# Will this change to a Trainium2 kernel pass its check?

The kernel runs 3 model parts in a row (sdxl, openelm, qwen317) on the 8 cores of one Trainium2 chip. It is written with Tile and Bass and kept as a source tree under src/, which a build step joins into one file. The check builds it, runs it in the instruction-level simulator with the race detector on, and compares the outputs with a reference. The source before the change passes.

## The change

~~~diff
--- a/src/common/linear.py
+++ b/src/common/linear.py
@@ -1,5 +1,6 @@
 def chain(nc, out, pairs, first=True):
     pairs = list(pairs)
     for n, (lhsT, rhs) in enumerate(pairs):
-        nc.tensor.matmul(out, lhsT, rhs, start=first and n == 0, stop=n == len(pairs) - 1)
+        made = nc.tensor.matmul(out, lhsT, rhs, start=first and n == 0, stop=n == len(pairs) - 1)
+    return made
 
--- a/src/common/mlp.py
+++ b/src/common/mlp.py
@@ -23,7 +23,4 @@
         chain(k.nc, ps[:], ((lhs(mt), rhs(c, mt)) for mt in range(mts)))
         k.copy(engines[c % len(engines)], out, ps[:])
         yield
-def run(work):
-    for _ in work:
-        pass
 
--- /dev/null
+++ b/src/common/pipeline.py
@@ -0,0 +1,45 @@
+from src.common.core import ALU, P
+from src.common.linear import chain
+class Sems:
+    def __init__(self, k):
+        self.pe, self.act, self.dve = (k.tc.alloc_semaphore(f"pipeline_{n}") for n in ("pe", "act", "dve"))
+def hidden(k, banks, reads, hid, tokens, kts, rhs, weight, mts, act, acts, bias=None):
+    nc, sems, n_mt, depth = k.nc, k.sems, len(mts), len(k.arena.banks[banks])
+    ps = [k.bank(banks, [P, tokens]) for _ in range(depth)]
+    columns = [k.tile("vectors")] if bias else []
+    done = {(sems.pe, 2 * n_mt): reads, (sems.act, n_mt): [*acts, *columns, *ps], (sems.dve, n_mt): [hid, *acts, *columns, *ps]}
+    with k.tc.tile_critical(name="mlp_hidden", done=done):
+        for i in range(2 * n_mt):
+            which, mt = divmod(i, n_mt)
+            bank, cols = ps[i % depth], slice(mts[mt], mts[mt] + P)
+            if i >= depth:
+                last = i - depth
+                nc.tensor.wait_ge(*((sems.act, last + 1) if last < n_mt else (sems.dve, last - n_mt + 1)))
+            chain(nc, bank[:], ((weight(which, n, cols), rhs(n)) for n in range(kts))).then_inc(sems.pe, 1)
+            engine = (nc.scalar, nc.vector)[which]
+            engine.wait_ge(sems.pe, i + 1)
+            if which == 0:
+                kw = {} if bias is None else {"bias": bias[0][:, mt : mt + 1]}
+                nc.scalar.activation(acts[mt][:], bank[:], act, **kw).then_inc(sems.act, 1)
+                continue
+            nc.vector.wait_ge(sems.act, mt + 1)
+            if bias is None:
+                made = nc.vector.tensor_mul(hid[:, mt, :], bank[:], acts[mt][:])
+            else:
+                made = nc.vector.scalar_tensor_tensor(out=hid[:, mt, :], in0=bank[:], scalar=bias[1][:, mt : mt + 1], in1=acts[mt][:], op0=ALU.add, op1=ALU.mult)
+            made.then_inc(sems.dve, 1)
+def down(k, banks, reads, part, outs, lhs, rhs, mts, cols):
+    nc, sems, depth = k.nc, k.sems, len(k.arena.banks[banks])
+    ps = [k.bank(banks, [P, cols]) for _ in range(depth)]
+    half = len(outs) // 2
+    done = {(sems.pe, len(outs)): reads, (sems.act, len(outs) - half): [part, *ps[0::2]], (sems.dve, half): [part, *ps[1::2]]}
+    with k.tc.tile_critical(name="mlp_down", done=done):
+        for c, out in enumerate(outs):
+            bank = ps[c % depth]
+            if c >= depth:
+                nc.tensor.wait_ge((sems.act, sems.dve)[c % 2], (c - depth) // 2 + 1)
+            chain(nc, bank[:], ((lhs(mt), rhs(c, mt)) for mt in range(mts))).then_inc(sems.pe, 1)
+            (nc.scalar, nc.vector)[c % 2].wait_ge(sems.pe, c + 1)
+            copy = (nc.scalar.copy, nc.vector.tensor_copy)[c % 2]
+            copy(out, bank[:]).then_inc((sems.act, sems.dve)[c % 2], 1)
+
--- a/src/openelm/ffn.py
+++ b/src/openelm/ffn.py
@@ -1,15 +1,28 @@
-from src.common import mlp
+from src.common import mlp, pipeline
 from src.common.core import ACT, P
 from src.common.linear import chain
 from src.openelm import config as cfg
-def work(k, half, banks):
+def parts(k, half):
     hT, hid, part = k.tile("o_h2T_all"), k.tile(f"o_hid{half}"), k.tile(f"o_part{half}")
     rhs = lambda n: hT[:, :, 32 * n + 16 * half : 32 * n + 16 * half + 16]
     weight = lambda i, n, cols: k.tile(f"o_w{('gate', 'up')[i]}{n % 4 // 2}")[:, n % 2, n // 4, cols]
     down = lambda c, mt: k.tile(f"o_wdown{c // 2}")[:, mt, cfg.PIECE * (c % 2) : cfg.PIECE * (c % 2 + 1)]
     acts = [k.tile(f"o_act{n}") for n in range(4)]
-    yield from mlp.hidden(k, banks, hid, P, cfg.KT, rhs, weight, cfg.MTS, ACT.Silu, acts)
-    yield from mlp.down(k, banks, [part[:, j, :] for j in range(4)], lambda mt: hid[:, mt, :], down, 4, cfg.PIECE)
+    first = (hid, P, cfg.KT, rhs, weight, cfg.MTS, ACT.Silu, acts)
+    return first, ([part[:, j, :] for j in range(4)], lambda mt: hid[:, mt, :], down, 4, cfg.PIECE)
+def critical(k, half, banks):
+    first, second = parts(k, half)
+    tiles = lambda *names: [k.tile(n) for n in names]
+    pipeline.hidden(k, banks, tiles("o_h2T_all", "o_wgate0", "o_wgate1", "o_wup0", "o_wup1"), *first)
+    pipeline.down(k, banks, tiles(f"o_hid{half}", "o_wdown0", "o_wdown1"), k.tile(f"o_part{half}"), *second)
+    send_parts(k, half)
+def background(k, half, banks):
+    first, second = parts(k, half)
+    yield from mlp.hidden(k, banks, *first)
+    yield from mlp.down(k, banks, *second)
+    send_parts(k, half)
+def send_parts(k, half):
+    part = k.tile(f"o_part{half}")
     k.exchange.scatter(f"o_part_all{half}", part[:], "R (S q) j c -> S (j q) R c", dst=k.tile(f"o_part_all{half}")[0:64, :, :], hold="arrived" if half == 0 else None)
 def total(k, half, group):
     ps, got = k.bank(group, [P, cfg.PIECE]), k.tile(f"o_part_all{half}")
--- a/src/qwen317/ffn.py
+++ b/src/qwen317/ffn.py
@@ -1,4 +1,4 @@
-from src.common import mlp
+from src.common import pipeline
 from src.common.core import ACT, P
 from src.common.linear import chain
 from src.qwen317 import config as cfg
@@ -9,13 +9,11 @@
     hT, hid, part = k.tile("q_hT_all"), k.tile("q_hid"), k.tile("q_part")
     rhs = lambda n: hT[:, :, 16 * n : 16 * n + 16]
     acts = [k.tile(f"q_act{n}") for n in range(6)]
-    work = mlp.hidden(k, "mm", hid, P, cfg.KT, rhs, lambda i, n, cols: weight(k, i, n, cols), cfg.MTS, ACT.Silu, acts)
     meanwhile()
-    mlp.run(work)
-    ps = [k.bank("mm", [P, 512]) for _ in range(4)]
-    for c in range(4):
-        chain(k.nc, ps[c][:], ((hid[:, mt, :], k.tile(f"q_wdown{c // 2}")[:, mt, c % 2 * 512 : c % 2 * 512 + 512]) for mt in range(6)))
-        k.copy("av"[c % 2], part[:, c, :], ps[c][:])
+    reads = [hT, *(k.tile(f"q_w{n}{j}") for n in ("gate", "up") for j in range(6))]
+    pipeline.hidden(k, "mm", reads, hid, P, cfg.KT, rhs, lambda i, n, cols: weight(k, i, n, cols), cfg.MTS, ACT.Silu, acts)
+    down = lambda c, mt: k.tile(f"q_wdown{c // 2}")[:, mt, c % 2 * 512 : c % 2 * 512 + 512]
+    pipeline.down(k, "mm", [hid, k.tile("q_wdown0"), k.tile("q_wdown1")], part, [part[:, c, :] for c in range(4)], lambda mt: hid[:, mt, :], down, len(cfg.MTS), 512)
     src = part[:].rearrange("p c n -> p (c n)").rearrange("p (j n) -> p j n", n=cfg.PIECE)
     k.exchange.scatter("q_part_all", src, "R (S q) j c -> S (j q) R c")
 def finish(k):
--- a/src/schedule.py
+++ b/src/schedule.py
@@ -2,8 +2,8 @@
 from src.common.arena import Arena
 from src.common.core import Core
 from src.common.exchange import Exchange
-from src.common.mlp import run
 from src.common.order import Filler, warm
+from src.common.pipeline import Sems
 from src.common.stages import AT
 from src.common.stream import Stream
 from src.openelm import attn as o_attn
@@ -80,9 +80,7 @@
     k.arena.set_banks(tr=(0, 1), mm=(4, 5, 2, 3), wide=(6,), stat=(7,), warm=(7,))
     y1 = ffn.begin(k, 1, "wide")
     warm(k, 12)
-    run(ffn.hidden(k, 1, "mm"))
-    run(ffn.down(k, 1, "mm"))
-    ffn.send_parts(k, 1)
+    ffn.critical(k, 1, "mm")
     resume(k, "s_red1")
     k.arena.set_banks(tr=(0, 1), mm=(2, 3, 6), bg=(4, 5), wide=(6, 3), acc=(7,), stat=(7,), warm=(7,))
     k.filler.add(ffn.background(k, 0, "bg"))
@@ -111,10 +109,10 @@
     k.exchange.open(["o_part_all0", "o_part_all1", "q_hT_all", "s_part_all0", "s_y_all1"], held=2)
     ffn.send_out(k, 1)
     k.exchange.zero(LAST)
-    run(o_ffn.work(k, 0, "mm"))
+    o_ffn.critical(k, 0, "mm")
     ffn.send_parts(k, 0)
     k.stream.gate(k.exchange.sent)
-    k.filler.add(o_ffn.work(k, 1, "bg"))
+    k.filler.add(o_ffn.background(k, 1, "bg"))
     k.filler.take(8)
     at(k, "o_red0")
     o_ffn.total(k, 0, "wide")
@@ -144,7 +142,7 @@
         k.arena = Arena(sbuf, psum, REGIONS + o_plan.REGIONS + q_plan.REGIONS)
         loads = {**load.weights(k), **o_load.weights(k), **q_load.weights(k)}
         k.stream = Stream(k, [(name, loads[name]) for name in LOADS])
-        k.exchange, k.filler = Exchange(k), Filler()
+        k.exchange, k.filler, k.sems = Exchange(k), Filler(), Sems(k)
         sdxl(k)
         openelm(k)
         qwen(k)
--- a/src/sdxl/ffn.py
+++ b/src/sdxl/ffn.py
@@ -1,4 +1,4 @@
-from src.common import mlp
+from src.common import mlp, pipeline
 from src.common.core import ACT, BF16, P
 from src.common.linear import chain
 from src.common.norms import layer_norm_pair
@@ -22,18 +22,23 @@
         k.nc.vector.tensor_mul(view(tmp[:]), turn[:, :, :, par, :], view(gain))
         k.nc.vector.tensor_add(own[:], tmp[:], bias)
         k.exchange.gather(f"s_h3T_all{par}", own[:].rearrange("p k n -> p (k n)"), "R p c -> S p R c", hold="arrived" if par == 1 else None)
-def hidden(k, par, banks):
+def hidden(k, par):
     hT, hid, bias = k.tile(f"s_h3T_all{par}"), k.tile(f"s_hid{par}"), (column(k, "sdxl_b_gate"), column(k, "sdxl_b_up"))
     rhs = lambda n: hT[:, :, n * 32 : (n + 1) * 32].rearrange("p r (h q) -> p h r q", h=2)
     weight = lambda i, n, cols: k.tile(f"s_w{('gate', 'up')[i]}{n % 2}")[:, n // 2, cols]
     acts = [k.tile(f"s_act{n}") for n in range(5)]
-    yield from mlp.hidden(k, banks, hid, 256, cfg.KT, rhs, weight, range(0, cfg.HID, P), ACT.Gelu_apprx_tanh, acts, bias)
-def down(k, par, banks):
+    return hid, 256, cfg.KT, rhs, weight, range(0, cfg.HID, P), ACT.Gelu_apprx_tanh, acts, bias
+def down(k, par, half):
     hid, part = k.tile(f"s_hid{par}"), k.tile(f"s_part{par}")
+    lhs = lambda mt: hid[:, mt, half * P : (half + 1) * P]
+    rhs = lambda c, mt: k.tile(f"s_wdown{c // 2}")[:, mt, c % 2 * 320 : c % 2 * 320 + 320]
+    return [part[:, j, half, :] for j in range(4)], lhs, rhs, cfg.HT, cfg.QUARTER
+def critical(k, par, banks):
+    tiles = lambda *names: [k.tile(n) for n in names]
+    pipeline.hidden(k, banks, tiles(f"s_h3T_all{par}", "s_wgate0", "s_wgate1", "s_wup0", "s_wup1"), *hidden(k, par))
     for half in range(2):
-        lhs = lambda mt: hid[:, mt, half * P : (half + 1) * P]
-        rhs = lambda c, mt: k.tile(f"s_wdown{c // 2}")[:, mt, c % 2 * 320 : c % 2 * 320 + 320]
-        yield from mlp.down(k, banks, [part[:, j, half, :] for j in range(4)], lhs, rhs, cfg.HT, cfg.QUARTER)
+        pipeline.down(k, banks, tiles(f"s_hid{par}", "s_wdown0", "s_wdown1"), k.tile(f"s_part{par}"), *down(k, par, half))
+    send_parts(k, par)
 def send_parts(k, par):
     part = k.tile(f"s_part{par}")
     k.exchange.scatter(f"s_part_all{par}", part[:].rearrange("p j h c -> p (j h) c"), "R (S q) a c -> S (a q) R c", hold="arrived" if par == 1 else None)
@@ -58,6 +63,7 @@
             at = 32 * j4 + 16 * half
             k.nc.sync.dma_start(out=rows[par, half, :, :, j4 * 320 : (j4 + 1) * 320], in_=every[at : at + 16, :, :])
 def background(k, par, banks):
-    yield from hidden(k, par, banks)
-    yield from down(k, par, banks)
+    yield from mlp.hidden(k, banks, *hidden(k, par))
+    for half in range(2):
+        yield from mlp.down(k, banks, *down(k, par, half))
 
~~~

## Review

The diff replaces tile-scheduled loops by two critical sections whose waits are written by hand and whose done= maps end conditions to tiles. This look starts from the names in the diff: where do the libraries define tile_critical and alloc_semaphore?

~~~text
$ grep -rnE 'tile_critical|alloc_semaphore' lib/concourse
(library or docs, not printed)
~~~

The grep in lib/concourse pointed to tile_rust.pyi, where alloc_semaphore stands at line 734 and tile_critical at line 849. This read of tile_rust.pyi asks what the done map promises: what is waited for on entry, what a condition releases on exit, and whether semaphore values start from zero in a second section that reuses the handle.

~~~text
$ cat -n lib/concourse/tile_rust.pyi | sed -n '845,924p'
(library or docs, not printed)
~~~

Lines 849 to 855 of tile_rust.pyi show that done maps a pair of semaphore and value to a list of APs, and nothing on entry waits, exit release or reset. Since these lines carry no text, this look asks the docs, from the same name tile_critical in the diff: what do they say about done and about counts across sections?

~~~text
$ grep -rnE 'tile_critical|done=|done map' docs
(library or docs, not printed)
~~~

The grep in docs pointed to programming-models/02-tile.md, lines 118 to 160; its excerpts show that the values in done= are counted anew in each section, so one Sems object may serve several sections, and that a tile listed under more than one key counts as free once every one of those values has been reached. This read of those lines asks which engines wait at the entry, what lies outside the map, and what Tile leaves to the kernel.

~~~text
$ cat -n docs/trainium-docs/programming-models/02-tile.md | sed -n '116,166p'
(library or docs, not printed)
~~~

Line 135 of 02-tile.md shows that done= removes the general entry wait and the drain, with exceptions named at lines 159 and 160, and line 157 that Tile offsets the body's wait_ge on a listed semaphore by its count at entry. This read of what follows line 166 asks which duties stay with the kernel inside the body.

~~~text
$ cat -n docs/trainium-docs/programming-models/02-tile.md | sed -n '166,200p'
(library or docs, not printed)
~~~

Item 2 of 02-tile.md (line 169) leaves body order to the kernel, so the question is whether PE's wait covers the last reader of a reused bank. In down, bank c % depth waits on semaphore c % 2: for odd depth the previous reader, c - depth, has the other parity. Other hazards are tiles missing from done, wrong lists, counts, banks shared and engine order. From the diff's schedule hunks: what depth does mm have at each call?

~~~text
$ cat -n src/schedule.py | sed -n '76,138p'
76	    oproj.cross_out(k)
77	    at(k, "s_ln3")
78	    ffn.norm_and_gather(k)
79	    resume(k, "s_ffn1")
80	    k.arena.set_banks(tr=(0, 1), mm=(4, 5, 2, 3), wide=(6,), stat=(7,), warm=(7,))
81	    y1 = ffn.begin(k, 1, "wide")
82	    warm(k, 12)
83	    run(ffn.hidden(k, 1, "mm"))
84	    run(ffn.down(k, 1, "mm"))
85	    ffn.send_parts(k, 1)
86	    resume(k, "s_red1")
87	    k.arena.set_banks(tr=(0, 1), mm=(2, 3, 6), bg=(4, 5), wide=(6, 3), acc=(7,), stat=(7,), warm=(7,))
88	    k.filler.add(ffn.background(k, 0, "bg"))
89	    k.filler.take(4)
90	    warm(k, 8)
91	    ffn.reduce(k, 1, y1)
92	def openelm(k):
93	    k.exchange.open(["o_kvT_all", "o_h2T_all"], held=2)
94	    k.arena.now = AT["o_in"]
95	    o_load.pad(k)
96	    k.stream.pump()
97	    k.nc.gpsimd.memset(k.tile("o_V")[:, :, :, 64:65], 1.0)
98	    o_inputs.run(k)
99	    at(k, "o_qkv")
100	    o_qkv.run(k)
101	    at(k, "o_kv")
102	    o_qkv.share_kv(k)
103	    resume(k, "o_attn")
104	    k.exchange.zero(["s_y_all1"])
105	    o_attn.attend(k)
106	    at(k, "o_wo")
107	    o_attn.project(k)
108	    k.filler.drain()
109	    warm(k, 14)
110	    resume(k, "o_ffn0")
111	    k.exchange.open(["o_part_all0", "o_part_all1", "q_hT_all", "s_part_all0", "s_y_all1"], held=2)
112	    ffn.send_out(k, 1)
113	    k.exchange.zero(LAST)
114	    run(o_ffn.work(k, 0, "mm"))
115	    ffn.send_parts(k, 0)
116	    k.stream.gate(k.exchange.sent)
117	    k.filler.add(o_ffn.work(k, 1, "bg"))
118	    k.filler.take(8)
119	    at(k, "o_red0")
120	    o_ffn.total(k, 0, "wide")
121	    at(k, "q_in")
122	    q_inputs.run(k)
123	    q_inputs.residual(k)
124	    ffn.reduce(k, 0, ffn.begin(k, 0, "wide"))
125	    k.filler.drain()
126	    k.exchange.open(["q_part_all", *LAST], held=0)
127	def qwen(k):
128	    resume(k, "q_ffn")
129	    k.arena.set_banks(tr=(0, 1), mm=(2, 3, 6, 7), bg=(4, 5), wide=(0, 1), warm=(4,))
130	    q_ffn.run(k, lambda: (ffn.send_out(k, 0), k.exchange.to_first("o_y_all0", k.tile("o_y0")[:])))
131	    o_ffn.total(k, 1, "bg")
132	    warm(k, 18)
133	    k.exchange.to_first("o_y_all1", k.tile("o_y1")[:])
134	    for par in (1, 0):
135	        ffn.store(k, par)
136	    o_ffn.store(k, 0)
137	    at(k, "q_out")
138	    q_ffn.finish(k)
~~~

Lines 80, 87 and 129 give mm four banks for sdxl (4, 5, 2, 3), then three (2, 3, 6), then four for qwen (2, 3, 6, 7); line 114 lies in openelm, between lines 87 and 129. This look, from the banks name in both the diff and those lines, asks whether another set_banks call replaces the three-bank set before line 114, and how bank picks memory.

~~~text
$ grep -rnE 'set_banks|def bank\b|def bank\(|banks\[|\.banks\b|def tile\(|"vectors"|BUFS|def column' src
src/sdxl/plan.py:15:    region("vectors", [66], F32, "s_attn", "q_in"),
src/sdxl/load.py:12:def columns(k):
src/schedule.py:49:    k.arena.set_banks(tr=(0, 1, 6, 7), warm=(5,))
src/schedule.py:55:    k.arena.set_banks(tr=(0, 1), mm=(2, 3, 4, 5), acc=(6, 7), stat=(7,), row=(2, 3, 4, 5), wide_row=(2, 4), warm=(6,))
src/schedule.py:80:    k.arena.set_banks(tr=(0, 1), mm=(4, 5, 2, 3), wide=(6,), stat=(7,), warm=(7,))
src/schedule.py:87:    k.arena.set_banks(tr=(0, 1), mm=(2, 3, 6), bg=(4, 5), wide=(6, 3), acc=(7,), stat=(7,), warm=(7,))
src/schedule.py:129:    k.arena.set_banks(tr=(0, 1), mm=(2, 3, 6, 7), bg=(4, 5), wide=(0, 1), warm=(4,))
src/common/arena.py:42:        self.banks, self.turn = {}, {}
src/common/arena.py:46:    def tile(self, name):
src/common/arena.py:49:    def set_banks(self, **groups):
src/common/arena.py:50:        self.banks, self.turn = groups, dict.fromkeys(groups, 0)
src/common/arena.py:51:    def bank(self, group, shape, dtype=mybir.dt.float32):
src/common/arena.py:52:        choice = self.banks[group]
src/common/core.py:12:    def tile(self, name):
src/common/core.py:17:    def bank(self, group, shape, dtype=F32):
src/common/vectors.py:18:    k.nc.scalar.copy(k.tile("vectors")[:], ps[:])
src/common/vectors.py:19:def column(k, name):
src/common/vectors.py:23:            return k.tile("vectors")[:, at : at + n]
src/openelm/attn.py:12:        nc.tensor.matmul(banks[u][:], k.ident[:], mask[:], start=True, stop=False)
src/openelm/attn.py:15:        nc.tensor.matmul(banks[u][:], q, kvT[:64, :, 32 * u : 32 * u + 32], start=False, stop=True)
src/openelm/attn.py:19:        nc.vector.tensor_reduce(out=small[:, u : u + 1], in_=banks[u][:], axis=X, op=ALU.max, negate=True)
src/openelm/attn.py:20:        nc.scalar.activation(k.tile(f"o_p{u}")[:], banks[u][:], ACT.Exp, bias=small[:, u : u + 1], scale=1.0)
~~~

The grep over src shows set_banks called on lines 49, 55, 80, 87 and 129 of schedule.py only, so mm has three banks at line 114 of openelm, and bank is in src/common/arena.py at line 51. This read of arena.py, where that grep pointed, asks whether three bank calls give three distinct places, and how Tile learns of reuse of a bank.

~~~text
$ cat -n src/common/arena.py | sed -n '1,65p'
1	from concourse import mybir
2	from src.common.stages import ORDER
3	SBUF_BYTES = 191 * 1024
4	BANKS = 8
5	BANK_BYTES = 2048
6	SIZES = {mybir.dt.float32: 4, mybir.dt.bfloat16: 2}
7	class Region:
8	    def __init__(self, name, shape, dtype, first, last, load=None):
9	        self.name, self.shape, self.dtype, self.first, self.last, self.offset = name, shape, dtype, first, last, None
10	        self.load = first if load is None else load
11	        size = SIZES[dtype]
12	        for n in shape[1:]:
13	            size *= n
14	        self.bytes = -(-size // 32) * 32
15	    def meets(self, other):
16	        return self.first <= other.last and other.first <= self.last
17	WEIGHTS = [(1, 1), (1, 0.5), (0.5, 0.5), (2, 1), (1, 2), (0, 1), (1, 0), (0.25, 0.5), (0.5, 1)]
18	def pack(regions, capacity=SBUF_BYTES):
19	    for n, (a, b) in enumerate(WEIGHTS):
20	        try:
21	            return place(sorted(regions, key=lambda r: -(r.bytes**a) * (r.last - r.first + 1) ** b), capacity)
22	        except MemoryError as e:
23	            if n == len(WEIGHTS) - 1:
24	                raise e
25	def place(regions, capacity):
26	    placed = []
27	    for r in regions:
28	        busy = sorted((o.offset, o.offset + o.bytes) for o in placed if o.meets(r))
29	        at = 0
30	        for lo, hi in busy:
31	            if at + r.bytes <= lo:
32	                break
33	            at = max(at, hi)
34	        if at + r.bytes > capacity:
35	            raise MemoryError(f"no room for {r.name} ({r.bytes} bytes, stages {r.first} to {r.last}) at {at}")
36	        r.offset = at
37	        placed.append(r)
38	    return {r.name: r for r in regions}
39	class Arena:
40	    def __init__(self, sbuf, psum, regions):
41	        self.sbuf, self.psum, self.regions, self.now, self.serial = sbuf, psum, pack(regions), 0, 0
42	        self.banks, self.turn = {}, {}
43	    def check(self, name):
44	        r = self.regions[name]
45	        assert r.first <= self.now <= r.last, f"{name} is planned for {ORDER[r.first]} to {ORDER[r.last]}, not {ORDER[self.now]}"
46	    def tile(self, name):
47	        r = self.regions[name]
48	        return self.sbuf.tile(list(r.shape), r.dtype, name=name, offset=r.offset)
49	    def set_banks(self, **groups):
50	        self.banks, self.turn = groups, dict.fromkeys(groups, 0)
51	    def bank(self, group, shape, dtype=mybir.dt.float32):
52	        choice = self.banks[group]
53	        first = choice[self.turn[group] % len(choice)]
54	        self.turn[group] += 1
55	        self.serial += 1
56	        return self.psum.tile(list(shape), dtype, name=f"{group}_{self.serial}", offset=first * BANK_BYTES)
~~~

Lines 51 to 56 of arena.py show that each bank call makes a new tile at choice[turn % len(choice)] * 2048, so three calls give three distinct banks and the body's c = 3 comes back to ps[0]. Core.tile and Core.bank were named at src/common/core.py lines 12 and 17. This read asks whether a repeated tile name returns one cached tile, which decides what the done lists cover.

~~~text
$ cat -n src/common/core.py | sed -n '1,50p'
1	from concourse import mybir
2	BF16, F32 = mybir.dt.bfloat16, mybir.dt.float32
3	ACT = mybir.ActivationFunctionType
4	ALU = mybir.AluOpType
5	X = mybir.AxisListType.X
6	P = 128
7	CORES = 8
8	class Core:
9	    def __init__(self, tc, ins, outs):
10	        self.tc, self.nc, self.ins, self.outs = tc, tc.nc, ins, outs
11	        self.tiles = {}
12	    def tile(self, name):
13	        self.arena.check(name)
14	        if name not in self.tiles:
15	            self.tiles[name] = self.arena.tile(name)
16	        return self.tiles[name]
17	    def bank(self, group, shape, dtype=F32):
18	        return self.arena.bank(group, shape, dtype)
19	    def copy(self, engine, out, in_):
20	        (self.nc.scalar.copy if engine == "a" else self.nc.vector.tensor_copy)(out, in_)
~~~

The diff keeps src/common/mlp.py for background work and drops its run. This read of mlp.py, named in the diff, asks how the old hidden and down took banks and engines for each chain, and so what kept a matmul behind the copy that read the same bank before the change.

~~~text
$ cat -n src/common/mlp.py | sed -n '1,40p'
1	from src.common.core import ALU, P
2	from src.common.linear import chain
3	def hidden(k, banks, hid, tokens, kts, rhs, weight, mts, act, acts, bias=None):
4	    nc = k.nc
5	    for mt, at in enumerate(mts):
6	        gate, kw = k.bank(banks, [P, tokens]), {}
7	        chain(nc, gate[:], ((weight(0, n, slice(at, at + P)), rhs(n)) for n in range(kts)))
8	        if bias is not None:
9	            kw["bias"] = bias[0][:, mt : mt + 1]
10	        nc.scalar.activation(acts[mt][:], gate[:], act, **kw)
11	        yield
12	    for mt, at in enumerate(mts):
13	        up = k.bank(banks, [P, tokens])
14	        chain(nc, up[:], ((weight(1, n, slice(at, at + P)), rhs(n)) for n in range(kts)))
15	        if bias is None:
16	            nc.vector.tensor_mul(hid[:, mt, :], up[:], acts[mt][:])
17	        else:
18	            nc.vector.scalar_tensor_tensor(out=hid[:, mt, :], in0=up[:], scalar=bias[1][:, mt : mt + 1], in1=acts[mt][:], op0=ALU.add, op1=ALU.mult)
19	        yield
20	def down(k, banks, outs, lhs, rhs, mts, cols, engines="av"):
21	    for c, out in enumerate(outs):
22	        ps = k.bank(banks, [P, cols])
23	        chain(k.nc, ps[:], ((lhs(mt), rhs(c, mt)) for mt in range(mts)))
24	        k.copy(engines[c % len(engines)], out, ps[:])
25	        yield
26	def run(work):
27	    for _ in work:
28	        pass
~~~

core.py lines 12 to 16 cache one tile per name, and mlp.py line 22 took a fresh bank tile for each c, so Tile saw the reuse that the new body hides. From the reads lists in the diff: do the weight tiles, mts counts and act tiles exist as listed?

~~~text
$ grep -rnE '(MTS|KT|HID|HT|PIECE|QUARTER) *=|[KHMTS, ]+(MTS|KT|HT) = |MTS|_w(gate|up|down)|q_w\{|_act\{|q_act|o_act|s_act[0-9{]|def weight|_part\{|"q_part"|q_hid|o_hid|s_hid' src
src/sdxl/config.py:7:KT = WIDTH // 128
src/sdxl/config.py:8:SRC_KT = SRC_WIDTH // 128
src/sdxl/config.py:9:HID = HIDDEN // 8
src/sdxl/config.py:10:HT = HID // 128
src/sdxl/config.py:14:QUARTER = WIDTH // 4
src/sdxl/plan.py:33:    *[region(f"s_wdown{c}", [5, 640], BF16, ("s_cq", "s_ln3")[c], "o_wo", ("s_cq", "s_ffn1")[c]) for c in range(2)],
src/sdxl/plan.py:78:    *[region(f"s_act{n}", [256], BF16, "s_ffn1", "o_wo") for n in range(5)],
src/sdxl/plan.py:79:    region("s_hid1", [5, 256], BF16, "s_ffn1", "s_ffn1"),
src/sdxl/plan.py:80:    region("s_hid0", [5, 256], BF16, "s_red1", "o_wo"),
src/sdxl/ffn.py:26:    hT, hid, bias = k.tile(f"s_h3T_all{par}"), k.tile(f"s_hid{par}"), (column(k, "sdxl_b_gate"), column(k, "sdxl_b_up"))
src/sdxl/ffn.py:29:    acts = [k.tile(f"s_act{n}") for n in range(5)]
src/sdxl/ffn.py:32:    hid, part = k.tile(f"s_hid{par}"), k.tile(f"s_part{par}")
src/sdxl/ffn.py:35:        rhs = lambda c, mt: k.tile(f"s_wdown{c // 2}")[:, mt, c % 2 * 320 : c % 2 * 320 + 320]
src/sdxl/ffn.py:38:    part = k.tile(f"s_part{par}")
src/sdxl/load.py:21:def weights(k):
src/sdxl/load.py:33:        out[f"s_wdown{c}"] = [(whole, tiled(w("down")[:, c * cfg.SPLIT : (c + 1) * cfg.SPLIT]))]
src/qwen317/config.py:3:KT = WIDTH // 128
src/qwen317/config.py:4:HID = HIDDEN // 8
src/qwen317/config.py:5:MTS = range(0, HID, 128)
src/qwen317/config.py:6:PIECE = WIDTH // 8
src/qwen317/plan.py:7:    *[region(f"q_w{n}{j}", [3 if j < 5 else 1, 768], BF16, START[n][j], "q_ffn", LOAD.get((n, j))) for n in ("gate", "up") for j in range(6)],
src/qwen317/plan.py:8:    *[region(f"q_wdown{c}", [6, 1024], BF16, ("q_in", "q_ffn")[c], "q_ffn", "q_ffn") for c in range(2)],
src/qwen317/plan.py:15:    *[region(f"q_act{n}", [128], BF16, "q_ffn", "q_ffn") for n in range(6)],
src/qwen317/plan.py:16:    region("q_hid", [6, 128], BF16, "q_ffn", "q_ffn"),
src/qwen317/plan.py:17:    region("q_part", [4, 512], BF16, "q_ffn", "end"),
src/qwen317/ffn.py:5:def weight(k, which, n, cols):
src/qwen317/ffn.py:7:    return k.tile(f"q_w{('gate', 'up')[which]}{j}")[:, m, cols]
src/qwen317/ffn.py:9:    hT, hid, part = k.tile("q_hT_all"), k.tile("q_hid"), k.tile("q_part")
src/qwen317/ffn.py:11:    acts = [k.tile(f"q_act{n}") for n in range(6)]
src/qwen317/ffn.py:12:    work = mlp.hidden(k, "mm", hid, P, cfg.KT, rhs, lambda i, n, cols: weight(k, i, n, cols), cfg.MTS, ACT.Silu, acts)
src/qwen317/ffn.py:17:        chain(k.nc, ps[c][:], ((hid[:, mt, :], k.tile(f"q_wdown{c // 2}")[:, mt, c % 2 * 512 : c % 2 * 512 + 512]) for mt in range(6)))
src/qwen317/load.py:13:def weights(k):
src/qwen317/load.py:17:            out[f"q_w{name}{j}"] = [(whole, tiled(w(name)[384 * j : 384 * (j + 1), :]))]
src/qwen317/load.py:18:        out[f"q_w{name}5"] = [(lambda t: t[:, 0, :], w(name)[1920:2048, :])]
src/qwen317/load.py:20:        out[f"q_wdown{c}"] = [(whole, tiled(w("down")[:, 1024 * c : 1024 * (c + 1)]))]
src/schedule.py:26:    *[f"q_wgate{j}" for j in range(6)], *[f"q_wup{j}" for j in range(6)], "q_wdown0", "q_wdown1",
src/openelm/config.py:5:KT = WIDTH // 128
src/openelm/config.py:6:PIECE = WIDTH // 4
src/openelm/config.py:7:HID = HIDDEN // 8
src/openelm/config.py:8:MTS = [0, 128, 256, 320]
(51 lines in all)
~~~

The regions list q_act0 to q_act5, q_w{gate,up}{0..5} and q_wdown0, q_wdown1, which match the qwen lists, and openelm MTS has 4 entries; the printed lines do not show the o_ regions or every sdxl one. This look, following the wait gap between ACT and PE, asks whether the docs say how the race detector judges order: by semaphore chains or by simulated time.

~~~text
$ grep -rnE 'race detect|race-detect|happens.before|vector clock|detect_race|data race' docs
(library or docs, not printed)
~~~

The grep in docs pointed to memories/02-psum.md lines 189 and 206: line 206 has the race detector raise PsumBankConflict when two engines use one bank and quadrant with no order between them; how it weighs simulated time was not shown. Does the check report a data race for openelm's c = 3 matmul against the c = 0 copy?

## Verdict

1. The change gives the calls outside the background work a new hidden and down, written as tile_critical bodies. Before, mlp.py line 22 took a fresh bank tile per piece, so Tile ordered each reuse. Now 02-tile.md line 118 leaves that order inside a body to the kernel.
2. set_banks is called on schedule.py lines 49, 55, 80, 87 and 129 only. sdxl (80) and qwen (129) give mm four banks, so down's four outputs reuse none. openelm's call at line 114 falls under line 87: mm=(2, 3, 6), depth 3.
3. There c = 3 takes ps[3 % 3] = ps[0], whose reader is the ACT copy of c = 0. PE waits on sems.dve, 3 % 2 = 1, for (3 - 3) // 2 + 1 = 1. That is DVE's copy of c = 1, for which the body writes one wait, on PE. Nothing puts ACT's copy of c = 0 before PE's overwrite.
4. The done map lists ps[0] under sems.act alone, though DVE reads it at c = 3: a later user of bank 2 can miss that read too.
5. hidden is closed for depth 3: act count last + 1, or dve count last - n_mt + 1, names the true reader; banks are listed under both.
6. Shared counts are closed: they are rebased per section (02-tile.md lines 147 and 157). The qwen lists match the plan; the o_ regions and some sdxl ones stay open, likely harmless.
7. Step 3 weighs most: an unordered ACT read and PE write of one bank, a data race.

Forecast: data race.

## The check

~~~text
tile_stack_sdxl_openelm_qwen317.py: 37 modules, 1467 lines
E   concourse.bass_interp.WorkerRaceCondition: Worker process crashed during simulation: 1 (exit code 1), 2 (exit code 1), 3 (exit code 1), 4 (exit code 1), 5 (exit code 1), 6 (exit code 1), 7 (exit code 1), 8 (exit code 1)
E   Worker 1 raised bass_rust.PsumBankConflict: PSUM bank conflict (core 0): PE WRITE(mm_150_2430) and the earlier Activation READ(mm_150_2430) both use PSUM bank 2, partitions 0-31, and nothing orders them: the earlier instruction is Activation instruction #89 and engine PE is only synchronized with Activation instructions through #88. Two engines may not access one 2048-byte PSUM bank within the same 32-partition quadrant at the same time, reads included and whether or not their bytes overlap (here partitions 0-127 on Activation and 0-127 on PE): the bank is one single-ported RAM per partition and the hardware does not arbitrate. On trn2 the NEFF runs to completion and NRT reports TRAINIUM_NC_ERROR_TYPE_PSUM_COLLISION (NRT_EXEC_COMPLETED_WITH_ERR, code 1004), a colliding read can return corrupted data and a colliding Activation or DVE write is mostly dropped; measured for every pairing of a PE write, an Activation read or write and a DVE read or write in one block, clean across quadrants and across banks. Order the two with a semaphore wait, or put them on different banks. (neuron-
E   Prior Instruction I-2440 : ACT TensorCopy wait:S[stream3]>=352 out=[dt.bfloat16@o_part0_2296_set:[[1536, 128], [1, 384]]] in=[dt.float32@mm_150_2430_set:[[384, 128], [1, 384]]]  update:S[pipeline_act]++1 layer=timed_kernel
E   Current Instruction I-2454 :  PE Matmult wait:S[pipeline_dve]>=14 out=[dt.float32@mm_150_2430_set:[[384, 128], [1, 384]]] in=[dt.bfloat16@o_wdown1_1659_set+384:[[3072, 128], [1, 384]], dt.bfloat16@o_hid0_2295_set:[[512, 128], [1, 128]]] start_tensor_calc=True stop_tensor_calc=False tile_size=(128, 128) tile_position=(0, 0)  layer=timed_kernel
E   Prior READ AP: PhysicalAccessPattern(ap=[[384, 128], [1, 384]], offset=0, dtype=dt.float32, dynamic_ap_info=None, memref='mm_150_2430', memsetref='mm_150_2430_set', shape_register=None, bass_ap=None)
E   Current WRITE AP: PhysicalAccessPattern(ap=[[384, 128], [1, 384]], offset=0, dtype=dt.float32, dynamic_ap_info=None, memref='mm_150_2430', memsetref='mm_150_2430_set', shape_register=None, bass_ap=None)
E   Prior Instruction Traceback:
E     File "test_sim_stack_sdxl_openelm_qwen317.py", line 1161, in test_tile_stack_sdxl_openelm_qwen317
E       _rtest()
E     File "test_sim_stack_sdxl_openelm_qwen317.py", line 867, in test_tile_stack_sdxl_openelm_qwen317
E       _ret = tile_stack_sdxl_openelm_qwen317_kernel(tc, ins, outs)
E     File "src/main.py:8, in tile_stack_sdxl_openelm_qwen317_kernel
E       schedule__run_all(tc, ins, outs)
E     File "src/schedule.py:147, in schedule__run_all
E       schedule__openelm(k)
E     File "src/schedule.py:112, in schedule__openelm
E       openelm_ffn__critical(k, 0, "mm")
E     File "src/openelm/ffn.py:17, in openelm_ffn__critical
E       common_pipeline__down(k, banks, tiles(f"o_hid{half}", "o_wdown0", "o_wdown1"), k.tile(f"o_part{half}"), *second)
E     File "src/common/pipeline.py:44, in common_pipeline__down
E       copy(out, bank[:]).then_inc((sems.act, sems.dve)[c % 2], 1)
E   Current Instruction Traceback:
E     File "test_sim_stack_sdxl_openelm_qwen317.py", line 1161, in test_tile_stack_sdxl_openelm_qwen317
E       _rtest()
E     File "test_sim_stack_sdxl_openelm_qwen317.py", line 867, in test_tile_stack_sdxl_openelm_qwen317
E       _ret = tile_stack_sdxl_openelm_qwen317_kernel(tc, ins, outs)
E     File "src/main.py:8, in tile_stack_sdxl_openelm_qwen317_kernel
E       schedule__run_all(tc, ins, outs)
E     File "src/schedule.py:147, in schedule__run_all
E       schedule__openelm(k)
E     File "src/schedule.py:112, in schedule__openelm
E       openelm_ffn__critical(k, 0, "mm")
E     File "src/openelm/ffn.py:17, in openelm_ffn__critical
E       common_pipeline__down(k, banks, tiles(f"o_hid{half}", "o_wdown0", "o_wdown1"), k.tile(f"o_part{half}"), *second)
E     File "src/common/pipeline.py:41, in common_pipeline__down
E       common_linear__chain(nc, bank[:], ((lhs(mt), rhs(c, mt)) for mt in range(mts))).then_inc(sems.pe, 1)
E     File "src/common/linear.py:4, in common_linear__chain
E       made = nc.tensor.matmul(out, lhsT, rhs, start=first and n == 0, stop=n == len(pairs) - 1)
E   (The other workers' errors are in this exception's `raised`, and on stderr.)
1 failed
~~~

## Finding the cause

The check did report a data race: a PsumBankConflict in openelm's down, the PE write against the Activation read of mm_150_2430 in bank 2. This patch takes the waited semaphore and count from piece c - depth and lists every bank under both copying engines. Does the kernel then pass the race detector and match the reference?

The message names the PE matmul at pipeline.py line 41 writing mm_150_2430 in bank 2, unordered against the earlier ACT copy of line 44. Line 87 of schedule.py before the change gives openelm mm=(2, 3, 6), so depth is 3. Piece c = 3 takes ps[0], read by ACT at c = 0, but the new wait in down picks its semaphore by c % 2, which is sems.dve, with count (3 - 3) // 2 + 1 = 1. The message shows that wait on pipeline_dve. It proves DVE's copy of c = 1, not ACT's of c = 0. Parity of c equals that of c - depth only for an even depth. The done map makes the same assumption: ps[0] is listed under act alone, although DVE reads it at c = 3.

~~~diff
--- a/src/common/pipeline.py
+++ b/src/common/pipeline.py
@@ -32,12 +32,13 @@
     nc, sems, depth = k.nc, k.sems, len(k.arena.banks[banks])
     ps = [k.bank(banks, [P, cols]) for _ in range(depth)]
     half = len(outs) // 2
-    done = {(sems.pe, len(outs)): reads, (sems.act, len(outs) - half): [part, *ps[0::2]], (sems.dve, half): [part, *ps[1::2]]}
+    done = {(sems.pe, len(outs)): reads, (sems.act, len(outs) - half): [part, *ps], (sems.dve, half): [part, *ps]}
     with k.tc.tile_critical(name="mlp_down", done=done):
         for c, out in enumerate(outs):
             bank = ps[c % depth]
             if c >= depth:
-                nc.tensor.wait_ge((sems.act, sems.dve)[c % 2], (c - depth) // 2 + 1)
+                last = c - depth
+                nc.tensor.wait_ge((sems.act, sems.dve)[last % 2], last // 2 + 1)
             chain(nc, bank[:], ((lhs(mt), rhs(c, mt)) for mt in range(mts))).then_inc(sems.pe, 1)
             (nc.scalar, nc.vector)[c % 2].wait_ge(sems.pe, c + 1)
             copy = (nc.scalar.copy, nc.vector.tensor_copy)[c % 2]
~~~

The kernel likely passes. At c = 3 PE waits for sems.act to reach 1, the copy of c = 0, and later users of the three banks wait for both engines' copies. The four-bank sections reach no such wait in down. The open point is any fault that the first stop hid.

~~~text
tile_stack_sdxl_openelm_qwen317.py: 37 modules, 1468 lines
Relative error of output 0 in the simulator: 5.029e-03
Relative error of output 1 in the simulator: 6.229e-03
Relative error of output 2 in the simulator: 7.345e-03
1 passed
~~~

The fix was run again with one part left out at a time (lines of the changed kernel):
- src/common/pipeline.py:35: not needed, the check passes without it.
- src/common/pipeline.py:40: needed, the last part left.

What is left of the fix, which passes:

~~~diff
--- a/src/common/pipeline.py
+++ b/src/common/pipeline.py
@@ -37,7 +37,8 @@
         for c, out in enumerate(outs):
             bank = ps[c % depth]
             if c >= depth:
-                nc.tensor.wait_ge((sems.act, sems.dve)[c % 2], (c - depth) // 2 + 1)
+                last = c - depth
+                nc.tensor.wait_ge((sems.act, sems.dve)[last % 2], last // 2 + 1)
             chain(nc, bank[:], ((lhs(mt), rhs(c, mt)) for mt in range(mts))).then_inc(sems.pe, 1)
             (nc.scalar, nc.vector)[c % 2].wait_ge(sems.pe, c + 1)
             copy = (nc.scalar.copy, nc.vector.tensor_copy)[c % 2]
~~~

## Why

In src/common/pipeline.py, down takes bank ps[c % depth] but chose PE's wait by c % 2. Line 87 of schedule.py before the change gives openelm three mm banks, so piece c = 3 returned to ps[0], which ACT copied from at c = 0, while PE waited on pipeline_dve for the count of DVE's copy of c = 1. The check stopped with PsumBankConflict on mm_150_2430: PE's write against ACT's earlier read, with nothing ordering them. Taking semaphore and count from last = c - depth let the check pass, also without the wider done lists.

In these runs, the overwrite of openelm's reused bank failed when PE's wait followed another engine's copy of another piece, and held when it was ordered behind the copy that had last read that bank.

Read before the verdict: lib/concourse/tile_rust.pyi:845-924, docs/trainium-docs/programming-models/02-tile.md:116-166, docs/trainium-docs/programming-models/02-tile.md:166-200, src/schedule.py:76-138, src/common/arena.py:1-65, src/common/core.py:1-50, src/common/mlp.py:1-40.
